# Will this change to a Trainium2 kernel pass its check?

The kernel runs 3 model parts in a row (wan, longf, mobilellm) on the 8 cores of one Trainium2 chip. It is written with Tile and Bass and kept as a source tree under src/, which a build step joins into one file. The check builds it, runs it in the instruction-level simulator with the race detector on, and compares the outputs with a reference. The source before the change passes.

## The change

~~~diff
--- a/src/longf/qkv.py
+++ b/src/longf/qkv.py
@@ -8,8 +8,8 @@
     kit.nc.gpsimd.memset(q[0:64, 1, :], 0.0)
 def over_rows(column, n=c.N):
     return column.unsqueeze(2).to_broadcast([128, column.shape[1], n])
-def gather(kit):
-    nc, x = kit.nc, kit.live["longf.x"]
+def gather(kit, x):
+    nc = kit.nc
     own = kit.sb("longf.x_own", [128, c.KT, c.N], BF16)
     nc.vector.tensor_copy(out=own[:], in_=x)
     kit.cross.gather("longf.x", [(kit.live["longf.xs"][:].rearrange("p r t i -> p r (t i)"),
--- a/src/schedule.py
+++ b/src/schedule.py
@@ -56,7 +56,6 @@
         kit.pid(engine)
     wan_mod.begin(kit)
     columns.begin(kit, "wan", [(f"wan.{n}", f"wan_{n}", t) for n, t in wan_plan.COLUMNS], nc.scalar)
-    kit.stream.run_ahead("wan.mod_in")
     wan_norm_in.begin(kit)
     kit.stream.run_ahead()
     consts.make(kit)
@@ -82,8 +81,10 @@
 def run(tc, ins, outs):
     kit = _open(tc, ins, outs)
     _begin(kit)
+    wan_mod.prepare(kit)
+    norms.tables(kit, kit.live["wan.silu"])
+    kit.in_order()
     wan_mod.first(kit)
-    norms.tables(kit, kit.live["wan.silu"])
     wan_norm_in.run(kit)
     columns.turn(kit, "wan")
     _begin_later(kit)
@@ -105,11 +106,9 @@
     wan_cross.run(kit)
     norm = wan_out.cross_attention(kit)
     kit.in_order()
-    wan_ffn.run(kit, norm)
+    wan_ffn.run(kit, norm, lambda y: longf_qkv.gather(kit, y[:, :longf_config.KT, wan_config.NEXT_FIRST:]))
     kit.in_order()
     norms.tables(kit)
-    kit.live["longf.x"] = kit.live["wan.y"][:, :longf_config.KT, wan_config.NEXT_FIRST:]
-    longf_qkv.gather(kit)
     longf_qkv.run(kit)
     kit.in_order()
     y0 = wan_emit.run(kit)
--- a/src/wan/ffn.py
+++ b/src/wan/ffn.py
@@ -21,7 +21,7 @@
     rows.ins = step.ins
     return hid
 SPEC = ffn.Spec("wan", c.KT, c.OWN, chunks(), _hidden, 4, "acc", resume=True, scale=lambda kit: kit.col["wan.gate2"])
-def run(kit, norm):
+def run(kit, norm, hand_on):
     nc, xT = kit.nc, kit.live["wan.xT"]
     h = kit.sb("wan.h2", [128, c.KT, c.OWN], BF16)
     with by_hand(kit):
@@ -30,10 +30,12 @@
     nc.vector.tensor_tensor(out=extra[:], in0=kit.col["wan.b_down"], in1=gate, op=ALU.mult)
     nc.gpsimd.tensor_tensor(out=xT[:], in0=xT[:], in1=extra[:].unsqueeze(2).to_broadcast([128, c.KT, c.OWN]), op=ALU.add)
     sums = ffn.run(kit, SPEC, h)
-    for t in range(c.KT):
-        nc.vector.scalar_tensor_tensor(out=xT[:, t, :], in0=sums[:, t, :], scalar=gate[:, t:t + 1], in1=xT[:, t, :],
-                                       op0=ALU.mult, op1=ALU.add)
     y, far = kit.sb("wan.y", [128, c.KT, c.OWN], BF16), kit.live["wan.ff_far"]
-    for t in (slice(0, 6), slice(6, 12)):
-        nc.vector.tensor_tensor(out=y[:, t], in0=far[:, t], in1=xT[:, t], op=ALU.add)
+    for half in (slice(0, 6), slice(6, 12)):
+        for t in range(half.start, half.stop):
+            nc.vector.scalar_tensor_tensor(out=xT[:, t, :], in0=sums[:, t, :], scalar=gate[:, t:t + 1], in1=xT[:, t, :],
+                                           op0=ALU.mult, op1=ALU.add)
+        nc.vector.tensor_tensor(out=y[:, half], in0=far[:, half], in1=xT[:, half], op=ALU.add)
+        if not half.start:
+            hand_on(y)
 
--- a/src/wan/mod.py
+++ b/src/wan/mod.py
@@ -17,7 +17,7 @@
     own = kit.sb("wan.mod_own", [128, 3], F32, turn)
     kit.nc.vector.tensor_copy(out=own[:], in_=ps[:])
     return own[:]
-def first(kit):
+def prepare(kit):
     nc, ident = kit.nc, kit.const["ident"]
     ps = kit.ps("small", [128, c.KT], BF16)
     nc.tensor.transpose(ps[:], kit.live["wan.cond"][:], ident[:c.KT, :c.KT])
@@ -29,10 +29,11 @@
     for i in (1, 4):
         at = bias[:, 12 * i:12 * i + 12]
         nc.vector.tensor_single_scalar(out=at, in_=at, scalar=1.0, op=ALU.add)
+def first(kit):
     all_ = kit.live["wan.mod_in"]
     kit.cross.gather("wan.mod_in", [(all_[:], _own(kit, 0, _product(kit, "mod_in", "small")))])
     flat = all_[:].rearrange("p r f -> p (r f)")
-    nc.vector.tensor_tensor(out=flat, in0=flat, in1=bias[:, :24], op=ALU.add)
+    kit.nc.vector.tensor_tensor(out=flat, in0=flat, in1=kit.live["wan.mod_bias"][:, :24], op=ALU.add)
     kit.col |= {"wan.shift1": flat[:, 0:12], "wan.gain1": flat[:, 12:24]}
 def rest(kit):
     all_, ps, pairs = kit.live["wan.mod_rest"], {}, []
~~~

## Review

The change drops the named run_ahead call, adds an in_order, and moves norms.tables and the longf.x gather. What do lines 1 to 80 of src/schedule.py show of the stage list, HOLDS and the calls in _begin?

~~~text
$ cat -n src/schedule.py | sed -n '1,80p'
1	from src.common import columns, consts, exchange, norms, positions
2	from src.common.arena import Arena
3	from src.common.exchange import Exchange
4	from src.common.kit import Kit
5	from src.common.stream import Stream
6	from src.wan import attend as wan_attend
7	from src.wan import config as wan_config
8	from src.wan import cross as wan_cross
9	from src.wan import cross_kv as wan_cross_kv
10	from src.wan import emit as wan_emit
11	from src.wan import ffn as wan_ffn
12	from src.wan import mix as wan_mix
13	from src.wan import mod as wan_mod
14	from src.wan import norm_in as wan_norm_in
15	from src.wan import out_proj as wan_out
16	from src.wan import plan as wan_plan
17	from src.wan import qkv as wan_qkv
18	from src.longf import attend as longf_attend
19	from src.longf import config as longf_config
20	from src.longf import emit as longf_emit
21	from src.longf import ffn as longf_ffn
22	from src.longf import out_proj as longf_out
23	from src.longf import plan as longf_plan
24	from src.longf import qkv as longf_qkv
25	from src.mobilellm import attend as mobile_attend
26	from src.mobilellm import config as mobile_config
27	from src.mobilellm import emit as mobile_emit
28	from src.mobilellm import ffn as mobile_ffn
29	from src.mobilellm import out_proj as mobile_out
30	from src.mobilellm import plan as mobile_plan
31	from src.mobilellm import qkv as mobile_qkv
32	RING_BYTES, LANES = 9 * 12288, 4
33	HOLDS = ("wan.mod_in", "wan.cq2", "mobilellm.q0", "longf.down0", "longf.down1", "mobilellm.gate0")
34	LIMIT = 207 * 1024
35	STAGES = ["begin", "wan.mod", "wan.norm", "wan.qkv", "wan.attend", "wan.mix", "wan.out", "wan.cross", "wan.cout",
36	          "wan.ffn", "longf.qkv", "wan.emit", "longf.attend", "longf.out", "longf.ffn", "mobilellm.norm", "mobilellm.qkv",
37	          "longf.emit", "mobilellm.attend", "mobilellm.out", "mobilellm.ffn", "mobilellm.emit", "end"]
38	def _loads():
39	    out = wan_plan.loads()
40	    at = [load.key for load in out].index("wan.down1") + 1
41	    return out[:at] + mobile_plan.early_loads() + out[at:] + longf_plan.loads() + mobile_plan.loads()
42	def _open(tc, ins, outs):
43	    kit = Kit(tc, tc.nc, {name: t[:] for name, t in ins.items()}, outs)
44	    bufs = [*consts.buffers(), *wan_plan.buffers(), *longf_plan.buffers(), *mobile_plan.buffers(), 
45	            *exchange.buffers(wan_plan.INBOX + wan_plan.INBOX_2 + longf_plan.INBOX + mobile_plan.INBOX)]
46	    bufs += columns.buffers("later", "wan.norm", "wan.out", "mobilellm.ffn")
47	    banks = wan_plan.BANKS | longf_plan.BANKS | mobile_plan.BANKS
48	    kit.arena = Arena(tc, STAGES, bufs, banks, RING_BYTES, LIMIT)
49	    kit.stream = Stream(kit, _loads(), RING_BYTES, LANES, HOLDS)
50	    kit.cross = Exchange(kit)
51	    kit.cross.open(wan_plan.INBOX, [], wan_plan.EXCHANGES)
52	    return kit
53	def _begin(kit):
54	    nc = kit.nc
55	    for engine in (nc.sync, nc.gpsimd):
56	        kit.pid(engine)
57	    wan_mod.begin(kit)
58	    columns.begin(kit, "wan", [(f"wan.{n}", f"wan_{n}", t) for n, t in wan_plan.COLUMNS], nc.scalar)
59	    kit.stream.run_ahead("wan.mod_in")
60	    wan_norm_in.begin(kit)
61	    kit.stream.run_ahead()
62	    consts.make(kit)
63	    positions.half(kit, "wan.half")
64	def _begin_later(kit):
65	    nc = kit.nc
66	    wan_cross_kv.begin(kit)
67	    wan_mix.begin(kit)
68	    later = [(f"longf.{n}", f"longf_{n}", t) for n, t in longf_plan.COLUMNS]
69	    later += [(f"mobilellm.{n}", f"mobilellm_{n}", t) for n, t in mobile_plan.COLUMNS]
70	    columns.begin(kit, "later", later, nc.gpsimd)
71	    columns.begin_pair(kit, "longf.pair_bias", ["longf_b_q", "longf_b_k", "longf_b_v"], longf_config.PAIRS, nc.gpsimd)
72	    positions.begin(kit, "mobilellm", mobile_config.SEGMENTS, 2)
73	    mobile_qkv.begin(kit)
74	def _prepare_later(kit):
75	    columns.turn(kit, "later")
76	    columns.turn_pair(kit, "longf.pair_bias", 3)
77	    longf_qkv.begin(kit)
78	    longf_attend.begin(kit)
79	    positions.causal_mask(kit, "mobilellm", 128)
80	    mobile_qkv.tables(kit)
~~~

The read showed lines 1 to 80: the stage list, HOLDS with wan.mod_in as its first entry, and _begin with two run_ahead calls. The calls around in_order lie below line 80 and were not shown. What order of calls does run give from line 81 to the end?

~~~text
$ cat -n src/schedule.py | sed -n '81,150p'
81	    mobile_qkv.zeros(kit)
82	def run(tc, ins, outs):
83	    kit = _open(tc, ins, outs)
84	    _begin(kit)
85	    wan_mod.first(kit)
86	    norms.tables(kit, kit.live["wan.silu"])
87	    wan_norm_in.run(kit)
88	    columns.turn(kit, "wan")
89	    _begin_later(kit)
90	    turns, gaps = wan_cross_kv.steps(kit)
91	    wan_qkv.run(kit, turns)
92	    wan_attend.run(kit, gaps + wan_mod.rest(kit))
93	    kit.in_order()
94	    wan_mod.rest_arrived(kit)
95	    wan_mix.own_rows(kit)
96	    wan_mix.run(kit)
97	    kit.cross.open(wan_plan.INBOX_2 + longf_plan.INBOX + mobile_plan.INBOX,
98	                   wan_plan.STAGE + longf_plan.STAGE + mobile_plan.STAGE,
99	                   ["wan.h_swap", "wan.ff_swap", "longf.x", "wan.emit", "longf.mix", "mobilellm.kv",
100	                    "longf.emit", "mobilellm.h_swap", "mobilellm.ff_swap", "mobilellm.emit"])
101	    wan_cross_kv.scale(kit)
102	    wan_out.self_attention(kit)
103	    _prepare_later(kit)
104	    kit.in_order()
105	    wan_cross.run(kit)
106	    norm = wan_out.cross_attention(kit)
107	    kit.in_order()
108	    wan_ffn.run(kit, norm)
109	    kit.in_order()
110	    norms.tables(kit)
111	    kit.live["longf.x"] = kit.live["wan.y"][:, :longf_config.KT, wan_config.NEXT_FIRST:]
112	    longf_qkv.gather(kit)
113	    longf_qkv.run(kit)
114	    kit.in_order()
115	    y0 = wan_emit.run(kit)
116	    longf_attend.run(kit)
117	    y0.send(2)
118	    kit.in_order()
119	    longf_out.run(kit)
120	    kit.in_order()
121	    longf_ffn.run(kit, (y0.send, y0.send))
122	    kit.in_order()
123	    kit.live["mobilellm.x"] = kit.live["longf.y"][:, :, longf_config.NEXT_FIRST:]
124	    mobile_qkv.norm(kit)
125	    mobile_qkv.run(kit)
126	    kit.in_order()
127	    y1 = longf_emit.run(kit)
128	    mobile_attend.run(kit)
129	    y0.finish()
130	    y1.send()
131	    kit.in_order()
132	    mobile_out.run(kit)
133	    kit.in_order()
134	    mobile_ffn.run(kit, (y1.send, y1.finish))
135	    kit.in_order()
136	    y2 = mobile_emit.run(kit)
137	    y2.send()
138	    y2.finish()
139	    kit.cross.close()
140	    kit.arena.close()
~~~

The order of run is known from lines 82 to 140. What do the lines of src/wan/mod.py around first do before the change, and which tiles do the product and the own copy use?

~~~text
$ cat -n src/wan/mod.py | sed -n '1,70p'
1	from functools import partial
2	from src.common import loads
3	from src.common.kit import ACT, ALU, BF16, F32
4	from src.common.matmul import chain
5	from src.wan import config as c
6	TILES = 6 * c.KT
7	def begin(kit):
8	    for name, source, n in (("wan.cond", kit.ins["wan_cond"][0], c.KT), ("wan.mod_bias_rows", kit.ins["wan_b_mod"], TILES)):
9	        rows = kit.sb(name, [n, 128], BF16)
10	        loads.start(kit, kit.nc.scalar, name, rows, [(rows[:], source.rearrange("(t p) -> t p", p=128))])
11	def _product(kit, key, group):
12	    w, ps, cond = kit.stream.take(f"wan.{key}"), kit.ps(group, [128, 3]), kit.live["wan.condT"]
13	    for j in range(3):
14	        chain(kit.nc, ps[:, j:j + 1], [(w[:, t, 128 * j:128 * j + 128], cond[:, t:t + 1]) for t in range(c.KT)])
15	    return ps
16	def _own(kit, turn, ps):
17	    own = kit.sb("wan.mod_own", [128, 3], F32, turn)
18	    kit.nc.vector.tensor_copy(out=own[:], in_=ps[:])
19	    return own[:]
20	def first(kit):
21	    nc, ident = kit.nc, kit.const["ident"]
22	    ps = kit.ps("small", [128, c.KT], BF16)
23	    nc.tensor.transpose(ps[:], kit.live["wan.cond"][:], ident[:c.KT, :c.KT])
24	    cond = kit.sb("wan.condT", [128, c.KT], BF16)
25	    kit.live["wan.silu"] = nc.scalar.activation(out=cond[:], in_=ps[:], func=ACT.Silu)
26	    ps, bias = kit.ps("small", [128, TILES], BF16), kit.sb("wan.mod_bias", [128, TILES], F32)
27	    nc.tensor.transpose(ps[:], kit.live["wan.mod_bias_rows"][:TILES, :], ident[:TILES, :TILES])
28	    nc.vector.tensor_copy(out=bias[:], in_=ps[:])
29	    for i in (1, 4):
30	        at = bias[:, 12 * i:12 * i + 12]
31	        nc.vector.tensor_single_scalar(out=at, in_=at, scalar=1.0, op=ALU.add)
32	    all_ = kit.live["wan.mod_in"]
33	    kit.cross.gather("wan.mod_in", [(all_[:], _own(kit, 0, _product(kit, "mod_in", "small")))])
34	    flat = all_[:].rearrange("p r f -> p (r f)")
35	    nc.vector.tensor_tensor(out=flat, in0=flat, in1=bias[:, :24], op=ALU.add)
36	    kit.col |= {"wan.shift1": flat[:, 0:12], "wan.gain1": flat[:, 12:24]}
37	def rest(kit):
38	    all_, ps, pairs = kit.live["wan.mod_rest"], {}, []
39	    def product(i):
40	        ps[i] = _product(kit, f"mod_rest{i}", "gap")
41	    def own(i):
42	        pairs.append((all_[:, i], _own(kit, i + 1, ps[i])))
43	        if i == 1:
44	            kit.cross.gather("wan.mod_rest", pairs)
45	    return [(partial(product, i), partial(own, i)) for i in range(2)]
46	def rest_arrived(kit):
47	    flat = kit.live["wan.mod_rest"][:].rearrange("p a r f -> p (a r f)")
48	    kit.nc.vector.tensor_tensor(out=flat, in0=flat, in1=kit.live["wan.mod_bias"][:, 24:], op=ALU.add)
49	    for i, name in enumerate(("gate1", "shift2", "gain2", "gate2")):
50	        kit.col[f"wan.{name}"] = flat[:, 12 * i:12 * i + 12]
~~~

In mod.py, first asks for wan.condT and wan.mod_bias and holds the gather. How does the arena place tiles?

~~~text
$ cat -n src/common/arena.py | sed -n '1,80p'
1	from contextlib import ExitStack
2	from dataclasses import dataclass
3	import concourse.bass as bass
4	from src.common.kit import F32
5	BANK = 2048
6	GRAIN = 32
7	@dataclass(frozen=True)
8	class Buf:
9	    name: str
10	    bytes: int
11	    first: str
12	    last: str
13	    copies: int = 1
14	    @property
15	    def slot(self):
16	        return -(-self.bytes // GRAIN) * GRAIN
17	def place(stages, bufs, base):
18	    at = {name: i for i, name in enumerate(stages)}
19	    done, out = [], {}
20	    for b in sorted(bufs, key=lambda b: (at[b.first], -b.slot * b.copies)):
21	        lo, hi, size = at[b.first], at[b.last], b.slot * b.copies
22	        assert lo <= hi, b
23	        busy = sorted((o, o + n) for o, n, x, y in done if not (y < lo or hi < x))
24	        spot = base
25	        for start, end in busy:
26	            if spot + size <= start:
27	                break
28	            spot = max(spot, end)
29	        done.append((spot, size, lo, hi))
30	        out[b.name] = spot
31	    return out, max(o + n for o, n, _, _ in done)
32	class Arena:
33	    def __init__(self, tc, stages, bufs, banks, ring_bytes, limit):
34	        self.bufs = {b.name: b for b in bufs}
35	        assert len(self.bufs) == len(bufs), "two buffers of one name"
36	        self.at, top = place(stages, bufs, ring_bytes)
37	        assert top <= limit, f"the plan needs {top} bytes per partition, {limit} are there"
38	        self.top, self.banks, self.turns = top, banks, dict.fromkeys(banks, 0)
39	        self.stack = ExitStack()
40	        self.sbuf = self.stack.enter_context(tc.tile_pool(name="arena", bufs=1))
41	        self.psum = self.stack.enter_context(tc.tile_pool(name="banks", bufs=1, space=bass.MemoryType.PSUM))
42	        self.count = 0
43	    def close(self):
44	        self.stack.close()
45	    def _name(self, name):
46	        self.count += 1
47	        return f"{name.replace('.', '_')}_{self.count}"
48	    def sb(self, name, shape, dtype, turn=0):
49	        b = self.bufs[name]
50	        return self.raw(name, shape, dtype, self.at[name] + turn % b.copies * b.slot, b.bytes)
51	    def raw(self, name, shape, dtype, offset, room):
52	        size = (4 if dtype == F32 else 2)
53	        for n in shape[1:]:
54	            size *= n
55	        assert size <= room, f"{name}: {size} bytes do not fit into {room}"
56	        name = self._name(name)
57	        return self.sbuf.tile(list(shape), dtype, offset=offset, name=name, tag=name)
58	    def ps(self, group, shape, dtype=F32):
59	        size = (4 if dtype == F32 else 2)
60	        for n in shape[1:]:
61	            size *= n
62	        run = -(-size // BANK)
63	        ring = self.banks[group]
64	        turn = self.turns[group]
65	        if turn % len(ring) + run > len(ring):
66	            turn += len(ring) - turn % len(ring)
67	        first = ring[turn % len(ring)]
68	        self.turns[group] = turn + run
69	        name = self._name("ps_" + group)
70	        return self.psum.tile(list(shape), dtype, offset=first * BANK, name=name, tag=name)
~~~

What do kit.sb, kit.ps, kit.in_order and kit.pid in src/common/kit.py do?

~~~text
$ cat -n src/common/kit.py | sed -n '1,80p'
1	from dataclasses import dataclass, field
2	from typing import Any
3	from concourse import mybir
4	BF16 = mybir.dt.bfloat16
5	F32 = mybir.dt.float32
6	ACT = mybir.ActivationFunctionType
7	ALU = mybir.AluOpType
8	AX = mybir.AxisListType
9	@dataclass
10	class Kit:
11	    tc: Any
12	    nc: Any
13	    ins: dict
14	    outs: list
15	    arena: Any = None
16	    stream: Any = None
17	    cross: Any = None
18	    const: dict = field(default_factory=dict)
19	    col: dict = field(default_factory=dict)
20	    live: dict = field(default_factory=dict)
21	    pids: dict = field(default_factory=dict)
22	    def sb(self, name, shape, dtype, turn=0):
23	        self.live[name] = self.arena.sb(name, shape, dtype, turn)
24	        return self.live[name]
25	    def pid(self, engine):
26	        if engine.engine not in self.pids:
27	            self.pids[engine.engine] = engine.partition_id()
28	        return self.pids[engine.engine]
29	    def in_order(self):
30	        self.tc.no_sync_barrier()
31	    def ps(self, group, shape, dtype=F32):
32	        return self.arena.ps(group, shape, dtype)
~~~

The arena places each Buf by stage with lifetimes lo to hi (arena.py 17 to 31). Which Bufs does src/wan/plan.py give for that placement, with their stages and sizes?

~~~text
$ cat -n src/wan/plan.py | sed -n '1,80p'
1	from src.common import columns, norms
2	from src.common.arena import Buf
3	from src.common.kit import BF16, F32
4	from src.common.stream import my_columns, rows
5	from src.wan import config as c
6	COLUMNS = [("b_q", 3), ("b_k", 3), ("g_qn", 3), ("g_kn", 3), ("b_v", 3), ("b_ck", 3), ("g_ckn", 3),
7	           ("g_cqn", 3), ("b_o", 12), ("b_cq", 12), ("b_co", 12), ("b_cv", 12), ("b_up", 18), ("b_down", 12)]
8	BANKS = {"mm": (0, 1, 2), "tr": (3, 4), "st": (5,), "small": (6, 7), "xt": (0, 1, 2, 3, 4, 5), "sc": (0, 1, 2, 3),
9	         "tp": (4, 5), "mix": (6,), "gap": (7,), "acc": (2, 3, 4, 5, 6, 7), "up": (0, 1)}
10	def chunks():
11	    widths = [min(128, c.FF_HERE - at) for at in range(0, c.FF_HERE, 128)]
12	    return [widths[i:i + c.FF_CHUNK] for i in range(0, len(widths), c.FF_CHUNK)]
13	def loads():
14	    out = [my_columns("wan.mod_in", "wan_w_mod", c.KT, 0, 384)]
15	    out += [rows(f"wan.{n}", f"wan_w_{n}", 0, c.KT, 0, 384) for n in ("k", "q", "v", "ck", "cv")]
16	    out += [my_columns(f"wan.mod_rest{i}", "wan_w_mod", c.KT, 3072 * (i + 1), 384) for i in range(2)]
17	    out += [rows(f"wan.{n}{i}", f"wan_w_{n}", 0, c.KT, 512 * i, 512) for n in ("o", "cq", "co") for i in range(3)]
18	    for i, widths in enumerate(chunks()):
19	        t = c.FF_CHUNK * i
20	        out.append(rows(f"wan.up{i}", "wan_w_up", 0, c.KT, 128 * t, sum(widths)))
21	        out.append(rows(f"wan.down{i}", "wan_w_down", t, len(widths), 0, c.D, widths[-1]))
22	    return out
23	INBOX = [("wan.mod_in", [128, 8, 3], F32, "begin", "wan.norm"), ("wan.mod_rest", [128, 2, 8, 3], F32, "begin", "wan.emit"),
24	         ("wan.ck", [128, 8, 3, 128], BF16, "begin", "wan.cross"),
25	         ("wan.cv", [128, 8, 384], BF16, "begin", "wan.cross"), ("wan.ck_ssqs", [128, 4, 2, 128], F32, "begin", "wan.out"),
26	         ("wan.ssqs_k", [128, 8, 4], F32, "begin", "wan.qkv"), ("wan.ssqs_q", [128, 8, 4], F32, "begin", "wan.attend"), ("wan.kT_far", [128, 3, 512], BF16, "begin", "wan.attend"),
27	         ("wan.v_far", [128, 4, 384], BF16, "begin", "wan.attend"), ("wan.mixes", [128, 8, 3, 64], BF16, "begin", "wan.out")]
28	EXCHANGES = ["wan.mod_in", "wan.mod_rest", "wan.ckv", "wan.ssq_k", "wan.ssq_q", "wan.swap_k", "wan.swap_v", "wan.mix"]
29	STAGE = [("wan.stage", [8, c.OWN, c.D])]
30	INBOX_2 = [(f"wan.{n}_far", [128, c.KT, c.OWN], BF16, "wan.out", "wan.ffn") for n in ("h", "ff")]
31	def buffers():
32	    tile = 2 * c.KT * 128
33	    out = columns.buffers("wan", "begin", "begin", "wan.emit")
34	    out += [
35	        Buf("wan.cond", 256, "begin", "wan.mod"), Buf("wan.condT", 32, "wan.mod", "wan.attend"),
36	        Buf("wan.mod_own", 12, "wan.mod", "wan.attend", 3),
37	        Buf("wan.mod_bias_rows", 256, "begin", "wan.mod"), Buf("wan.mod_bias", 288, "wan.mod", "wan.out"),
38	        Buf("wan.mem", 3072, "wan.norm", "wan.qkv"), Buf("wan.memT", tile, "wan.qkv", "wan.attend"),
39	        Buf("wan.ck_own", 768, "wan.qkv", "wan.mix"), Buf("wan.cv_own", 768, "wan.qkv", "wan.mix"),
40	        Buf("wan.ck_sq", 256, "wan.attend", "wan.attend", 3), Buf("wan.ck_ssq", 512, "wan.attend", "wan.mix"),
41	        Buf("wan.ck_gain", 12, "wan.qkv", "wan.attend"),
42	        Buf("wan.ck_rstd", 1024, "wan.mix", "wan.cross"),
43	        Buf("wan.xrow", 3072, "begin", "wan.norm", 4), Buf("wan.xhat", 3072, "wan.norm", "wan.norm", 2),
44	        Buf("wan.bn", 96, "wan.norm", "wan.norm", 4), Buf("wan.hT", 4 * tile, "wan.norm", "wan.qkv"),
45	        Buf("wan.trig_rows", 512, "begin", "wan.norm", 2), Buf("wan.trig_twice", 1024, "wan.norm", "wan.norm", 2),
46	        Buf("wan.cos", 1024, "wan.norm", "wan.qkv"), Buf("wan.sin", 1024, "wan.norm", "wan.qkv"),
47	        Buf("wan.pre", 1024, "wan.qkv", "wan.qkv", 3), Buf("wan.sq", 1024, "wan.qkv", "wan.qkv", 3),
48	        Buf("wan.rope.a", 2048, "wan.qkv", "wan.qkv", 2), Buf("wan.rope.b", 2048, "wan.qkv", "wan.qkv", 2),
49	        Buf("wan.qT", 3072, "wan.qkv", "wan.attend"), Buf("wan.kT", 3072, "wan.qkv", "wan.attend"),
50	        Buf("wan.v", 3072, "wan.qkv", "wan.attend"), Buf("wan.ssq_k", 16, "wan.qkv", "wan.attend"), Buf("wan.ssq_q", 16, "wan.qkv", "wan.attend"),
51	        Buf("wan.half", 4, "begin", "wan.attend"),
52	        Buf("wan.ssq_sum", 48, "wan.qkv", "wan.attend", 2),
53	        Buf("wan.rstd_k", 16, "wan.qkv", "wan.qkv"), Buf("wan.rstd_q", 16, "wan.attend", "wan.attend"), Buf("wan.diag", 512, "wan.qkv", "wan.qkv", 2),
54	        Buf("wan.small", 16, "wan.attend", "wan.attend", 4), Buf("wan.p", 2048, "wan.attend", "wan.attend", 3),
55	        Buf("wan.pT", 8192, "wan.attend", "wan.attend", 2), Buf("wan.mix", 3072, "wan.attend", "wan.mix"),
56	        Buf("wan.xown", 3072, "wan.norm", "wan.mix"), Buf("wan.bias_o", 48, "wan.mix", "wan.out"),
57	        Buf("wan.xT", 2 * tile, "wan.mix", "wan.emit"), Buf("wan.xb", tile, "wan.out", "wan.cross"),
58	        Buf("wan.cqT", tile, "wan.cross", "wan.cross"), Buf("wan.cq_sq", tile, "wan.cross", "wan.cross"),
59	        Buf("wan.cq_rstd", 4, "wan.cross", "wan.cross"),
60	        Buf("wan.cs.small", 16, "wan.cross", "wan.cross", 4), Buf("wan.cp", 1024, "wan.cross", "wan.cross", 3),
61	        Buf("wan.cpT", 1024, "wan.cross", "wan.cross", 3), Buf("wan.cmix", tile, "wan.cross", "wan.cout"),
62	        Buf("wan.h2", tile, "wan.ffn", "wan.ffn"), Buf("wan.hid_own", 1024, "wan.ffn", "wan.ffn", 3), Buf("wan.hid_far", 1024, "wan.ffn", "wan.ffn", 3),
63	        Buf("wan.ff_out", 2 * c.KT * c.OWN, "wan.ffn", "wan.emit"),
64	        Buf("wan.bias_down", 48, "wan.ffn", "wan.ffn"),
65	        Buf("wan.y", tile, "wan.ffn", "longf.out"), Buf("wan.yrow", 3072, "wan.emit", "mobilellm.norm"),
66	    ]
67	    return out + norms.buffers("wan.n2", c.KT, c.OWN, "wan.cout", "wan.ffn")
~~~

The HOLDS tuple of schedule.py 33 starts with wan.mod_in and the change removes the run_ahead that names it. What do run_ahead and the hold logic in src/common/stream.py do, and would the loads still reach wan.mod_in?

~~~text
$ cat -n src/common/stream.py | sed -n '1,80p'
1	from dataclasses import dataclass
2	from typing import Callable
3	import concourse.bass as bass
4	from concourse import mybir
5	from src.common.kit import BF16
6	SYNC = mybir.DependencyInfo(mybir.DependencyClass.Sync, mybir.DependencyReason.DATA)
7	PIECES = 4
8	@dataclass(frozen=True)
9	class Load:
10	    key: str
11	    shape: tuple
12	    parts: Callable
13	    buffer: str = None
14	def rows(key, name, k0, kts, c0, cols, last=128):
15	    def parts(kit):
16	        w, full = kit.ins[name], kts - (last < 128)
17	        out, n = [], max(1, -(-full // PIECES))
18	        for t in range(0, full, n):
19	            k = min(n, full - t)
20	            source = w[(k0 + t) * 128:(k0 + t + k) * 128, c0:c0 + cols].rearrange("(t p) c -> p t c", p=128)
21	            out.append((slice(0, 128), slice(t, t + k), source))
22	        if last < 128:
23	            first = (k0 + full) * 128
24	            out.append((slice(0, last), full, w[first:first + last, c0:c0 + cols]))
25	        return out
26	    return Load(key, (128, kts, cols), parts)
27	def my_columns(key, name, kts, c0, cols):
28	    def parts(kit):
29	        at = bass.ds(kit.pid(kit.nc.sync) * cols + c0, cols)
30	        return [(slice(0, 128), slice(0, kts), kit.ins[name][:, at].rearrange("(t p) c -> p t c", p=128))]
31	    return Load(key, (128, kts, cols), parts)
32	def pair_columns(key, names, kts, pairs):
33	    def parts(kit):
34	        at = bass.ds(kit.pid(kit.nc.sync) % pairs * 128, 128)
35	        return [(slice(0, 128), i, kit.ins[n][:, at].rearrange("(t p) c -> p t c", p=128)) for i, n in enumerate(names)]
36	    return Load(key, (128, len(names), kts, 128), parts)
37	class Stream:
38	    def __init__(self, kit, loads, ring_bytes, lanes, holds):
39	        self.kit, self.loads, self.ring_bytes = kit, loads, ring_bytes
40	        self.index = {load.key: i for i, load in enumerate(loads)}
41	        self.begun, self.last, self.gate = 0, None, None
42	        self.order = [load.key for load in loads if not load.buffer]
43	        self.holds = [self.index[key] for key in holds] + [len(loads)]
44	        self.tiles, self.live, self.at = {}, {}, 0
45	        self.sems, self.lane = [kit.tc.alloc_semaphore(f"stream{i}") for i in range(lanes)], 0
46	    def has(self, key):
47	        return key in self.index
48	    def _place(self, i):
49	        if self.loads[i].buffer:
50	            return 0, 0
51	        size = 2
52	        for n in self.loads[i].shape[1:]:
53	            size *= n
54	        size = -(-size // 32) * 32
55	        at = self.at if self.at + size <= self.ring_bytes else 0
56	        if any(lo < at + size and at < hi for lo, hi in self.live.values()):
57	            return None
58	        return at, at + size
59	    def _start(self, i, lo, hi):
60	        load, kit, counts, nc, done = self.loads[i], self.kit, {}, self.kit.nc, {}
61	        if load.buffer:
62	            t = kit.sb(load.buffer, load.shape, BF16)
63	        else:
64	            t = kit.arena.raw(f"w_{load.key}", load.shape, BF16, lo, hi - lo)
65	            self.live[i], self.at = (lo, hi), hi
66	        with kit.tc.tile_critical(name=f"load_{load.key}", done=done):
67	            if self.gate is not None:
68	                after, self.gate = self.gate, None
69	                kit.tc.add_manual_dep(kit.tc.active_crit_inst, after, SYNC, reason="the stream's pause")
70	            for p, f, source in load.parts(kit):
71	                sem = self.sems[self.lane % len(self.sems)]
72	                self.lane += 1
73	                counts[sem] = counts.get(sem, 0) + 16
74	                nc.sync.dma_start(out=t[p, f], in_=source).then_inc(sem, 16)
75	            done.update({(sem, n): [t] for sem, n in counts.items()})
76	        self.tiles[i] = t
77	    def run_ahead(self, most=None):
78	        end = self.holds[0] + 1 if most is None else self.index[most] + 1
79	        while self.begun < min(end, len(self.loads)) and (place := self._place(self.begun)):
80	            self._start(self.begun, *place)
~~~

Lines 77 to 80 show run_ahead ends at the first hold plus one when no name is given, so the first hold, wan.mod_in, gives the same end unless holds was popped. The gather order on Pool and the in_order in wan.mod are open hazards. The buffers of consts and columns also enter the arena (schedule.py 44 to 46), and their sizes decide the offsets. The sizes of consts are still missing. What are they, and what are FIRST and LAST?

~~~text
$ cat -n src/common/consts.py | sed -n '1,34p'
1	from src.common.arena import Buf
2	from src.common.kit import ALU, BF16, F32
3	FIRST, LAST = "begin", "end"
4	EPS = (1e-6, 1e-5)
5	def buffers():
6	    sizes = {"ident": 256, "ident32": 512, "ones": 256, "ones32": 512, "turn_pairs": 256, "turn_halves": 256, "eps": 8}
7	    return [Buf(f"const.{n}", b, FIRST, LAST) for n, b in sizes.items()]
8	def _mark(nc, view, pattern, base, fill):
9	    nc.gpsimd.affine_select(out=view, in_=view, pattern=pattern, compare_op=ALU.not_equal, fill=fill,
10	                            base=base, channel_multiplier=1)
11	def make(kit):
12	    nc = kit.nc
13	    for name, dtype in (("ident", BF16), ("ident32", F32)):
14	        t = kit.sb(f"const.{name}", [128, 128], dtype)
15	        nc.gpsimd.memset(t[:], 0.0)
16	        _mark(nc, t[:], [[-1, 128]], 0, 1.0)
17	        kit.const[name] = t
18	    for name, dtype in (("ones", BF16), ("ones32", F32)):
19	        t = kit.sb(f"const.{name}", [128, 128], dtype)
20	        nc.gpsimd.memset(t[:], 1.0)
21	        kit.const[name] = t
22	    t = kit.sb("const.eps", [128, 2], F32)
23	    for i, eps in enumerate(EPS):
24	        nc.gpsimd.memset(t[:, i:i + 1], eps)
25	        kit.const[f"eps{eps}"] = t[:, i:i + 1]
26	    t = kit.sb("const.turn_pairs", [128, 64, 2], BF16)
27	    nc.gpsimd.memset(t[:], 0.0)
28	    _mark(nc, t[:, :, 0], [[-2, 64]], -1, -1.0)
29	    _mark(nc, t[:, :, 1], [[-2, 64]], 0, 1.0)
30	    kit.const["turn_pairs"] = t
31	    t = kit.sb("const.turn_halves", [128, 2, 2, 32], BF16)
32	    nc.gpsimd.memset(t[:], 0.0)
33	    for a in range(2):
34	        _mark(nc, t[:, a, 0, :], [[-1, 32]], -64 * a - 32, -1.0)
~~~

consts.py 5 to 7 give the sizes of consts. Which Bufs come from columns, and of what sizes, and when does columns.turn read its rows?

~~~text
$ cat -n src/common/columns.py | sed -n '1,36p'
1	import concourse.bass as bass
2	from src.common import loads
3	from src.common.arena import Buf
4	from src.common.kit import BF16, F32
5	def buffers(name, first, turned, last):
6	    return [Buf(f"{name}.rows", 256, first, turned), Buf(f"{name}.cols", 512, turned, last)]
7	def begin(kit, name, vectors, engine):
8	    rows, at, moves = kit.sb(f"{name}.rows", [128, 128], BF16), 0, []
9	    if any(kit.ins[source].shape[0] % 128 for _, source, _ in vectors):
10	        kit.nc.vector.memset(rows[:], 0.0)
11	    for _, source, n in vectors:
12	        vector, full = kit.ins[source], kit.ins[source].shape[0] // 128
13	        moves.append((rows[at:at + full, :], vector[:128 * full].rearrange("(t p) -> t p", p=128)))
14	        if full < n:
15	            moves.append((rows[at + full:at + n, :vector.shape[0] - 128 * full], vector[128 * full:].unsqueeze(0)))
16	        at += n
17	    loads.start(kit, engine, f"{name}.rows", rows, moves)
18	    kit.live[f"{name}.vectors"] = vectors
19	def turn(kit, name):
20	    vectors, at = kit.live[f"{name}.vectors"], 0
21	    cols = kit.sb(f"{name}.cols", [128, 128], F32)
22	    for key, _, n in vectors:
23	        kit.col[key] = cols[:, at:at + n]
24	        at += n
25	    turn_rows(kit, kit.live[f"{name}.rows"], cols, at)
26	def turn_rows(kit, rows, cols, count):
27	    ps = kit.ps("small", [128, count], BF16)
28	    kit.nc.tensor.transpose(ps[:], rows[:count, :], kit.const["ident"][:count, :count])
29	    kit.nc.vector.tensor_copy(out=cols[:, :count], in_=ps[:])
30	def begin_pair(kit, name, sources, pairs, engine):
31	    rows, at = kit.sb(f"{name}_rows", [128, 128], BF16), bass.ds(kit.pid(engine) % pairs * 128, 128)
32	    loads.start(kit, engine, name, rows, [(rows[i:i + 1, :], kit.ins[s][at].unsqueeze(0)) for i, s in enumerate(sources)])
33	def turn_pair(kit, name, count):
34	    turn_rows(kit, kit.live[f"{name}_rows"], kit.sb(name, [128, count], F32), count)
~~~

Working arena.py 17 to 31 gives wan.rows in bytes of wan.mod_own and wan.condT, with stages begin and wan.mod. columns.py 19 to 29 shows wan.rows is read in turn, at schedule.py 88, after first writes condT in overlapping bytes (41568 against rows from 41472 past the ring). The change puts in_order between the two. Which docs lines define no_sync_barrier and offset slots?

~~~text
$ grep -rnE 'no_sync_barrier|pool\.tile\([^)]*offset=' docs
(library or docs, not printed)
~~~

The grep pointed to line 48 of docs/trainium-docs/programming-models/02-tile.md, which says tiles placed by offset may overlap and that Tile still adds waits on the earlier tile; the line was cut. Is a reader that stands later in the program counted among the users waited for?

~~~text
$ cat -n docs/trainium-docs/programming-models/02-tile.md | sed -n '40,76p'
(library or docs, not printed)
~~~

Line 48 of 02-tile.md says the first write waits for the last use of a tile written earlier on the bytes, and lines 62 and 63 tell of builds stopped for a deadlock; the lines did not show the barrier. Which lines of 02-tile.md say whether the scheduler may move code across it?

~~~text
$ grep -rnE '(scheduled|scheduler|reorder|across|hoist|moves?).{0,120}(barrier|in_order)|(barrier).{0,120}(reorder|across|scheduler)' docs/trainium-docs/programming-models/02-tile.md
(library or docs, not printed)
~~~

Does the check show that the new in_order, with wan.rows and wan.condT on the same bytes, makes a cycle of waits?

## Verdict

1. The change splits wan_mod.first and puts in_order (kit.py 29-30, no_sync_barrier) after prepare; columns.turn("wan"), schedule.py 88, falls behind it. It also moves the longf.x gather into wan_ffn.run; the Pool queue and remote counts were not fully read: open, weighed as small.
2. wan.rows lives from begin to begin (plan.py 33, columns.py 6). Working place() (arena.py 17-31) gives it bytes 41472-41728 above the ring; at wan.mod, mod_own (3 x 32) takes 41472-41568 and condT 41568-41600. So condT lies on wan.rows.
3. The transpose in turn (columns.py 28) still reads wan.rows. Tile makes the first write to condT wait for the last use of wan.rows (02-tile.md 48). Before, no in_order stood between, so the transpose could likely be scheduled ahead of that write.
4. Now the condT activation is before the barrier and the transpose after it. The write waits for the read, the read for the barrier: a cycle. This weighs most.
5. Loads: without the named run_ahead, holds[0]+1 gives the same end (stream.py 78), so wan.mod_in still loads, only later.

Forecast: deadlock.

## The check

~~~text
tile_stack_wan_longf_mobilellm.py: 45 modules, 1862 lines
E   concourse.bass_interp.DeadlockException: Deadlock detected!
E   Tile wan_condT_30_225 (needed by I-226, InstActivation from src/wan/mod.py:25) is waiting for a slot of tag 'wan_condT_30' (without tag= or offset=, a tile's tag is its name) of pool 'arena' (bufs=1); live tiles on the bytes of that tag's free slots: wan_rows_13_127.
E   If tiles on the same bytes must be live at the same time, give one of them other bytes, for example with offset= or a larger ring window.
Core 0 deadlocked waiting for tile slot wan_condT_30_225 (space=SB, bytes=4096, tag=Some("wan_condT_30_arena_95")) in I-226
(cores stuck: [0]; every core's waits and its program are in check.log)
1 failed
~~~

## Finding the cause

The message shows the build finds wan.condT waiting for a slot while wan.rows is live on its bytes, at src/wan/mod.py 25. A cure could turn the columns before prepare. Which lines of src/ ask for the small group or call columns.turn, so that the bank turns can be followed?

~~~text
$ grep -rnE '"small"|\.turn\(|turn_rows\(|turn_pair\(' src
src/wan/norm_in.py:23:        ps, out = kit.ps("small", [128, c.HALF], BF16), kit.sb(f"wan.{name}", [128, c.HALF], BF16)
src/wan/plan.py:8:BANKS = {"mm": (0, 1, 2), "tr": (3, 4), "st": (5,), "small": (6, 7), "xt": (0, 1, 2, 3, 4, 5), "sc": (0, 1, 2, 3),
src/wan/mod.py:22:    ps = kit.ps("small", [128, c.KT], BF16)
src/wan/mod.py:26:    ps, bias = kit.ps("small", [128, TILES], BF16), kit.sb("wan.mod_bias", [128, TILES], F32)
src/wan/mod.py:34:    kit.cross.gather("wan.mod_in", [(all_[:], _own(kit, 0, _product(kit, "mod_in", "small")))])
src/wan/qkv.py:25:        self.quarter[j] = rope.turn(kit, "tr", self.pre[j][:], [128, c.HALF],
src/mobilellm/qkv.py:42:    quarter = rope.turn(kit, "bmm", pre[:], wide, kit.const["turn_halves"][:].rearrange("p a b e -> p (a b e)"))
src/schedule.py:74:    columns.turn(kit, "later")
src/schedule.py:75:    columns.turn_pair(kit, "longf.pair_bias", 3)
src/schedule.py:89:    columns.turn(kit, "wan")
src/common/columns.py:25:    turn_rows(kit, kit.live[f"{name}.rows"], cols, at)
src/common/columns.py:26:def turn_rows(kit, rows, cols, count):
src/common/columns.py:27:    ps = kit.ps("small", [128, count], BF16)
src/common/columns.py:33:def turn_pair(kit, name, count):
src/common/columns.py:34:    turn_rows(kit, kit.live[f"{name}_rows"], kit.sb(name, [128, count], F32), count)
~~~

The in_order also stands between wan_norm_in.begin and wan_norm_in.run. Which tiles does src/wan/norm_in.py write on each side of it, and which columns does it read?

~~~text
$ cat -n src/wan/norm_in.py | sed -n '1,60p'
1	import concourse.bass as bass
2	from src.common import loads
3	from src.common.kit import ALU, BF16, F32
4	from src.common.norms import affine, inverse_root
5	from src.wan import config as c
6	def begin(kit):
7	    nc = kit.nc
8	    half = kit.pid(nc.sync) % 2
9	    for t in range(c.HALF_TILES):
10	        x = kit.sb("wan.xrow", [128, c.D], BF16, t)
11	        kit.live[f"wan.xrow{t}"] = x
12	        loads.start(kit, nc.sync, f"wan.x{t}", x, [(x[:], kit.ins["wan_x"][bass.ds(half * c.HALF + 128 * t, 128), :])])
13	    for i, name in enumerate(("cos", "sin")):
14	        rows = kit.sb("wan.trig_rows", [128, c.HALF_TILES, 64], BF16, i)
15	        kit.live[f"wan.{name}_rows"] = rows
16	        loads.start(kit, nc.gpsimd, f"wan.{name}", rows, [(rows[:], kit.ins[f"wan_{name}"].rearrange("(t p) e -> p t e", p=128))])
17	def run(kit):
18	    nc, ident = kit.nc, kit.const["ident"]
19	    for i, name in enumerate(("cos", "sin")):
20	        twice = kit.sb("wan.trig_twice", [128, c.HALF_TILES, 64, 2], BF16, i)
21	        rows = kit.live[f"wan.{name}_rows"]
22	        nc.gpsimd.tensor_copy(out=twice[:], in_=rows[:].unsqueeze(3).to_broadcast([128, c.HALF_TILES, 64, 2]))
23	        ps, out = kit.ps("small", [128, c.HALF], BF16), kit.sb(f"wan.{name}", [128, c.HALF], BF16)
24	        for t in range(c.HALF_TILES):
25	            nc.tensor.transpose(ps[:, 128 * t:128 * t + 128], twice[:, t].rearrange("p e b -> p (e b)"), ident[:])
26	        nc.vector.tensor_copy(out=out[:], in_=ps[:])
27	    banks = [kit.ps("xt", [128, 2, c.HALF], BF16) for _ in range(c.KT // 2)]
28	    for t in range(c.HALF_TILES):
29	        x, bn = kit.live[f"wan.xrow{t}"], kit.sb("wan.bn", [128, 24], F32, t)
30	        for g in range(3):
31	            ins = nc.vector.bn_stats(out=bn[:, 6 * g:6 * g + 6], in_=x[:, 512 * g:512 * g + 512])
32	            if (t, g) == (2, 0):
33	                kit.stream.resume(ins)
34	        nc.vector.bn_aggr(out=bn[:, 18:20], in_=bn[:, 0:18].rearrange("p (g s) -> p g s", s=6))
35	        inverse_root(kit, bn[:, 20:21], bn[:, 19:20], 1.0, c.EPS)
36	        xhat = kit.sb("wan.xhat", [128, c.D], BF16, t)
37	        nc.vector.tensor_scalar(out=xhat[:], in0=x[:], scalar1=bn[:, 18:19], scalar2=bn[:, 20:21],
38	                                op0=ALU.subtract, op1=ALU.mult)
39	        for f in range(c.KT):
40	            nc.tensor.transpose(banks[f // 2][:, f % 2, 128 * t:128 * t + 128], xhat[:, 128 * f:128 * f + 128], ident[:])
41	    hT = kit.sb("wan.hT", [128, c.KT, c.HALF], BF16)
42	    gain, shift = kit.col["wan.gain1"], kit.col["wan.shift1"]
43	    for f in range(c.KT):
44	        affine(kit, f, hT[:, f, :], banks[f // 2][:, f % 2, :], gain[:, f:f + 1], shift[:, f:f + 1])
~~~

The tile-slot message was printed in the result, but the log may hold more about the instructions that stand in the cycle. Which lines of check.log name I-226, wan_rows, a barrier, or what a live tile still waits for?

~~~text
$ grep -rnE 'I-226|wan_rows|barrier|waiting' check.log
2:Core 0, ins I-233, InstLoadActFuncSet from src/common/norms.py:13 deadlocked waiting for instruction I-226, InstActivation from src/wan/mod.py:25 to start in instruction I-233
3:Core 0, ins I-234, InstTileBarrier from src/common/kit.py:30 deadlocked waiting for instruction I-226, InstActivation from src/wan/mod.py:25 to start in instruction I-234
4:Core 0, ins I-234, InstTileBarrier from src/common/kit.py:30 deadlocked waiting for instruction I-233, InstLoadActFuncSet from src/common/norms.py:13 to start in instruction I-234
5:Core 0, ins I-236, InstMatmult from src/common/matmul.py:4 deadlocked waiting for instruction I-226, InstActivation from src/wan/mod.py:25 to complete in instruction I-236
6:Core 0, ins I-236, InstMatmult from src/common/matmul.py:4 deadlocked waiting for instruction I-234, InstTileBarrier from src/common/kit.py:30 to start in instruction I-236
7:Core 0, ins I-237, InstMatmult from src/common/matmul.py:4 deadlocked waiting for instruction I-226, InstActivation from src/wan/mod.py:25 to complete in instruction I-237
8:Core 0, ins I-237, InstMatmult from src/common/matmul.py:4 deadlocked waiting for instruction I-234, InstTileBarrier from src/common/kit.py:30 to start in instruction I-237
9:Core 0, ins I-237, InstMatmult from src/common/matmul.py:4 deadlocked waiting for instruction I-236, InstMatmult from src/common/matmul.py:4 to start in instruction I-237
10:Core 0, ins I-238, InstMatmult from src/common/matmul.py:4 deadlocked waiting for instruction I-226, InstActivation from src/wan/mod.py:25 to complete in instruction I-238
11:Core 0, ins I-238, InstMatmult from src/common/matmul.py:4 deadlocked waiting for instruction I-237, InstMatmult from src/common/matmul.py:4 to start in instruction I-238
12:Core 0, ins I-238, InstMatmult from src/common/matmul.py:4 deadlocked waiting for instruction I-234, InstTileBarrier from src/common/kit.py:30 to start in instruction I-238
13:Core 0, ins I-239, InstMatmult from src/common/matmul.py:4 deadlocked waiting for instruction I-226, InstActivation from src/wan/mod.py:25 to complete in instruction I-239
14:Core 0, ins I-239, InstMatmult from src/common/matmul.py:4 deadlocked waiting for instruction I-238, InstMatmult from src/common/matmul.py:4 to start in instruction I-239
15:Core 0, ins I-239, InstMatmult from src/common/matmul.py:4 deadlocked waiting for instruction I-234, InstTileBarrier from src/common/kit.py:30 to start in instruction I-239
16:Core 0, ins I-240, InstMatmult from src/common/matmul.py:4 deadlocked waiting for instruction I-226, InstActivation from src/wan/mod.py:25 to complete in instruction I-240
17:Core 0, ins I-240, InstMatmult from src/common/matmul.py:4 deadlocked waiting for instruction I-239, InstMatmult from src/common/matmul.py:4 to start in instruction I-240
18:Core 0, ins I-240, InstMatmult from src/common/matmul.py:4 deadlocked waiting for instruction I-234, InstTileBarrier from src/common/kit.py:30 to start in instruction I-240
[cut]
~~~

The log shows InstTileBarrier I-234 waiting for I-226 to start, and begin in norm_in.py writes wan.xrow and wan.trig_rows, both of stage begin. Does the kernel pass once the columns are turned ahead of prepare, on the same side of the barrier as wan.condT?

The message names wan.condT, written by I-226 (Silu, src/wan/mod.py 25), waiting for a slot while wan.rows is live on its bytes. plan.py 33 ends wan.rows at stage begin, so the arena lays condT at 41568-41600 above the ring, inside wan.rows at 41472-41728. Tile lets condT be written after the last use of wan.rows, the transpose in columns.py 28, called by columns.turn after wan_norm_in.run. The change put kit.in_order() between prepare and that call, so the barrier I-234 waits for I-226 to start, the transpose waits for the barrier, and I-226 waits for the transpose. Before the change no barrier stood there, and the scheduler could issue the transpose first. Turning the columns ahead of prepare should remove the cycle; the small banks then go 6 (turn), 7 and 6 (prepare), 7 (product).

~~~diff
--- a/src/schedule.py
+++ b/src/schedule.py
@@ -81,12 +81,12 @@
 def run(tc, ins, outs):
     kit = _open(tc, ins, outs)
     _begin(kit)
+    columns.turn(kit, "wan")
     wan_mod.prepare(kit)
     norms.tables(kit, kit.live["wan.silu"])
     kit.in_order()
     wan_mod.first(kit)
     wan_norm_in.run(kit)
-    columns.turn(kit, "wan")
     _begin_later(kit)
     turns, gaps = wan_cross_kv.steps(kit)
     wan_qkv.run(kit, turns)
~~~

The build should find the last use of wan.rows ahead of the barrier, give wan.condT its bytes, and schedule the kernel. The run on 8 cores will likely match the reference, since only the order changes; the early longf.x gather inside wan_ffn.run is one part that no run has tried.

~~~text
tile_stack_wan_longf_mobilellm.py: 45 modules, 1862 lines
Relative error of output 0 in the simulator: 2.248e-03
Relative error of output 1 in the simulator: 4.395e-03
Relative error of output 2 in the simulator: 5.137e-03
1 passed
~~~

The fix was run again with one part left out at a time (lines of the changed kernel):
- src/schedule.py:84: needed; without it: E   KeyError: 'wan.g_ckn'
- src/schedule.py:89: needed; without it: E   concourse.bass_interp.DeadlockException: Deadlock detected!

## Why

The build stopped because wan.condT waited for a slot while wan.rows was live on its bytes. For tiles placed with offset=, 02-tile.md has a first write wait for the last use of tiles written earlier on those bytes. The change put kit.in_order() between wan.condT's write (src/wan/mod.py:25) and columns.turn, which reads wan.rows (src/common/columns.py:28). check.log shows barrier I-234 waiting for I-226, that write, to start; the read's own wait is not printed. Turning the columns ahead of prepare passed, the rest of the change kept; keeping the later call too brought back "Deadlock detected!", its log not printed.

In these runs, the write of wan.condT and the last read of wan.rows passed with no in_order between their calls, whichever came first, and deadlocked with that read behind an in_order that followed the write.

Read before the verdict: src/schedule.py:1-80, src/schedule.py:81-150, src/wan/mod.py:1-70, src/common/arena.py:1-80, src/common/kit.py:1-80, src/wan/plan.py:1-80, src/common/stream.py:1-80, src/common/consts.py:1-34, src/common/columns.py:1-36, docs/trainium-docs/programming-models/02-tile.md:40-76.
